# Will this change to a Trainium2 kernel pass its check?

The kernel runs 3 model parts in a row (loftr, wavlm, wan) on the 8 cores of one Trainium2 chip. It is written with Tile and Bass and kept as a source tree under src/, which a build step joins into one file. The check builds it, runs it in the instruction-level simulator with the race detector on, and compares the outputs with a reference. The source before the change passes.

## The change

~~~diff
--- a/src/common/consts.py
+++ b/src/common/consts.py
@@ -21,6 +21,7 @@
     ("vecs2", [128, 104], F32, "CK", 6848),
     ("rows2", [128, 128], BF16, "WF", 7680),
     ("eye", [128, 128], F32, "AC", 0),
+    ("zero", [128, 768], BF16, "WM", 9216),
     ("table", [128, TABLE - 128], F32, "AC", 20864),
 ]
 def table_data():
--- a/src/common/exchange.py
+++ b/src/common/exchange.py
@@ -1,15 +1,26 @@
 from contextlib import ExitStack
 from src.common.direct import send_all
 ALL = [list(range(8))]
+RING = 8
 GATHER, SCATTER, ROWS = "R p f -> S p R f", "R p S f -> S p R f", "R (S p) f -> S (R p) f"
 class Exchange:
     def __init__(self, tc):
-        self.tc, self.last = tc, None
+        self.tc, self.last, self.open, self.taken = tc, None, {}, 0
+    def settle(self, stream=None):
+        if stream in self.open:
+            cc, slot, count, sources, _ = self.open.pop(stream)
+            cc.wait_inc(slot, count, acquire_for_writing=sources, block_collective=True)
+    def _take(self, slots, stream):
+        self.settle(stream)
+        self.taken += slots
+        for other in [o for o, sends in self.open.items() if self.taken - sends[-1] > RING]:
+            self.settle(other)
     def _sends(self, pairs, stream=None, **how):
         tc = self.tc
         with ExitStack() as stack:
             if self.last is not None:
                 stack.enter_context(tc.issue_after(self.last))
+            self._take(len(pairs) + 1, stream)
             outs = [dst for dst, _ in pairs]
             cc = stack.enter_context(tc.collective(replica_groups=ALL, shared_outs=outs, sems=len(pairs) + 1, stream=stream))
             *slots, sent = cc.sems
@@ -17,27 +28,30 @@
                 cc.remote_dma_broadcast_einops(dst, src, remote_sem=got, local_sem=sent, **how)
                 for got, (dst, src) in zip(slots, pairs)
             ]
-            own = tc.nc.gpsimd.remote_dma_broadcast_local_sem_inc * len(pairs)
-            cc.wait_inc(sent, own, acquire_for_writing=[src for _, src in pairs], block_collective=True)
             for got, inc, (dst, _) in zip(slots, incs, pairs):
                 cc.wait_inc(got, inc, acquire=[dst])
+            own = tc.nc.gpsimd.remote_dma_broadcast_local_sem_inc * len(pairs)
+            self.open[stream] = (cc, sent, own, [src for _, src in pairs], self.taken - len(pairs) - 1)
             self.last = cc.last_trigger.ins
     def gather(self, *pairs, pattern=GATHER, stream=None):
         self._sends(pairs, stream=stream, repeat=pattern)
     def scatter(self, *pairs, pattern=SCATTER):
         self._sends(pairs, rearrange=pattern)
+    def after(self, arrived):
+        pool = self.tc.nc.gpsimd
+        with self.tc.issue_after(self.last):
+            gate = pool.keepalive_nop([pool.lower_ap(arrived)])
+        self.last = gate.ins
     def direct(self, outs, parcels, targets, stream):
         tc = self.tc
         with ExitStack() as stack:
             if self.last is not None:
                 stack.enter_context(tc.issue_after(self.last))
+            self._take(2, stream)
             cc = stack.enter_context(tc.collective(
                 replica_groups=ALL, shared_outs=outs, sems=2, stream=stream, alternate_barrier_sems=True))
             send_all(tc, cc, parcels, targets, outs)
-    def quiet_gather(self, dst, src, pattern, after):
-        pool = self.tc.nc.gpsimd
-        with self.tc.issue_after(self.last):
-            gate = pool.keepalive_nop([pool.lower_ap(after)])
-        self.last = gate.ins
-        self._sends([(dst, src)], stream="quiet", repeat=pattern)
+    def finish(self):
+        for stream in list(self.open):
+            self.settle(stream)
 
--- /dev/null
+++ b/src/common/root.py
@@ -0,0 +1,16 @@
+class Rows:
+    def __init__(self, nc, name, rows, dtype):
+        self.nc, self.rows = nc, rows
+        self.all = nc.dram_tensor(name, [8, rows, 768], dtype)
+    def clear(self, lane, engine, zero):
+        dst = self.all[:, :, :].rearrange("r p f -> (r p f)").rearrange("(a b f) -> a b f", a=128, f=768)
+        src = zero[:, :].unsqueeze(1).to_broadcast([128, self.rows * 8 // 128, 768])
+        lane.up(engine.dma_start(out=dst, in_=src), 16)
+        lane.holds(self.all, zero)
+    def send(self, x, src, after):
+        x.after(after)
+        x.direct([self.all[:, :, :]], lambda rank: [(self.all[rank, :, :], src[:, :])], lambda rank: [0], "root")
+    def store(self, engine, out, first=0, rows=None):
+        rows = rows or self.rows
+        engine.dma_start(out=out.rearrange("(r p) f -> r p f", p=rows), in_=self.all[:, first : first + rows, :])
+
--- a/src/loftr/layer.py
+++ b/src/loftr/layer.py
@@ -8,6 +8,7 @@
 def opening(h, s, k, t, ins):
     nc = h.nc
     with h.section("loftr_front", [*s.ring, s.small, s.rows]):
+        nc.gpsimd.memset(k["zero"][:, :], 0.0)
         nc.gpsimd.memset(t["l_qa"][:, :, :], 0.0)
         nc.gpsimd.memset(t["l_qb"][:, :, :], 0.0)
         nc.gpsimd.memset(t["l_sm"][:, :, 80:128], 0.0)
@@ -36,7 +37,7 @@
         h.dve.holds(*_names(t, "xT", "c", "sq", "rs", "n", "h", "kT", "e1", "v1", "send"), *used)
         h.dve.holds(*(k[n] for n in ("ident", "ones", "vecs")))
         h.act.holds(*_names(t, "c", "sq", "e1", "v1", "knat", "send", "n", "h"), k["vecs"], *used)
-        h.pool.holds(*_names(t, "qa", "qb", "sm"), *(k[n] for n in ("flip", "swap", "causal", "pick80", "pick64", "earlier", "every", "percore", "cols", "table", "eye")))
+        h.pool.holds(*_names(t, "qa", "qb", "sm"), *(k[n] for n in ("flip", "swap", "causal", "pick80", "pick64", "earlier", "every", "percore", "cols", "table", "eye", "zero")))
 def queries(h, k, t):
     with h.section("loftr_queries"):
         front.queries(h, k, t)
--- a/src/schedule.py
+++ b/src/schedule.py
@@ -2,6 +2,7 @@
 from src.common.arena import Arena, BF16
 from src.common.exchange import ROWS, Exchange
 from src.common.lanes import Hands, Lane
+from src.common.root import Rows
 from src.common.stream import Stream
 from src.loftr import front as loftr_front
 from src.loftr import layer as loftr
@@ -30,13 +31,14 @@
     ins = {name: v[:] for name, v in ins.items()}
     ins["table"] = nc.inline_tensor(consts.table_data(), name="table_in")[:, :]
     ins["percore"] = nc.inline_tensor(consts.per_core_data().reshape(8 * 128, consts.PER_CORE), name="percore_in")[:, :]
-    y0_all = nc.dram_tensor("y0_all", [8, 80, 768], BF16)
-    y1_all = nc.dram_tensor("y1_all", [8, 64, 768], BF16)
+    y0, y1 = Rows(nc, "y0_all", NA + NB, BF16), Rows(nc, "y1_all", NA, BF16)
     loftr.opening(h, s, k, l, ins)
-    with s.block(h, "stream_loftr", small=[s.late]):
+    with s.block(h, "stream_loftr", small=[s.late, s.bias]):
         wan_loads.mem_rows(s, n, ins)
         wan_loads.cross_columns(s, n, ins)
         wan_loads.bias_rows(s.late, nc.sync, n, ins)
+        for rows in (y0, y1):
+            rows.clear(s.bias, nc.sync, k["zero"])
     wavlm.zeros(h, k, w)
     x.scatter((l["l_got"][:, :], l["l_send"][:, :]), pattern=ROWS)
     with s.block(h, "stream_loftr_o", gate=l["l_got"]):
@@ -72,7 +74,7 @@
     wan.cond(h, k, n)
     wan.modulation(h, k, n)
     x.gather((n["n_modg"][:, :].rearrange("p (r c) -> p r c", r=8), n["n_msend"][:, :]), stream="mod")
-    x.quiet_gather(y0_all[:, :, :], l["l_ynat"][:, :], "R p f -> S R p f", w["w_xg1"][:, :, :, :])
+    y0.send(x, l["l_ynat"], w["w_xg1"][:, :, :, :])
     with s.block(h, "stream_cq0", gate=w["w_xg1"]):
         wan_loads.square(s, n, ins, "cq", range(0, 2))
     wavlm.feed_forward(h, k, w)
@@ -86,9 +88,9 @@
     wavlm.finish(h, k, w)
     wan.input_norm(h, k, n, w)
     x.gather((flat(n["n_ng"]), flat3(n["n_wn"])))
-    x.quiet_gather(
-        n["n_kv2g"][:, :, :, :, :].rearrange("p t a r c -> p (t a) r c"), flat(n["n_kvs2"], "p t a c -> p (t a) c"),
-        "R p j c -> S p j R c", n["n_ng"][:, :, :, :])
+    x.after(n["n_ng"][:, :, :, :])
+    x.gather((n["n_kv2g"][:, :, :, :, :].rearrange("p t a r c -> p (t a) r c"), flat(n["n_kvs2"], "p t a c -> p (t a) c")),
+             pattern="R p j c -> S p j R c", stream="quiet")
     wan.fold(h, n, range(3, 6))
     wan.keep_warm(h, k, 12)
     with s.block(h, "stream_cq3", gate=n["n_ng"]):
@@ -96,6 +98,7 @@
         wan_loads.square(s, n, ins, "o", range(0, 1))
     wan.queries_keys(h, k, n)
     x.gather((n["n_sg"][:, :], n["n_srow"][:, :]), pattern="R p f -> S (R p) f")
+    x.settle("quiet")
     wan.values_rope(h, k, n)
     wan.keep_warm(h, k, 6, bank=5)
     with s.block(h, "stream_co", gate=n["n_sg"]):
@@ -114,18 +117,19 @@
     with s.block(h, "stream_ffn"):
         wan_loads.feed_forward(s, n, ins)
     x.gather(*((flat(n[f"n_hg{c}"]), flat3(n[f"n_h3{c}"])) for c in range(4)))
-    x.quiet_gather(y1_all[:, :, :], w["w_ynat"][:, :], "R p f -> S R p f", n["n_hg3"][:, :, :, :])
-    y0 = outs[0]
+    y1.send(x, w["w_ynat"], n["n_hg3"][:, :, :, :])
     gate = nc.sync.keepalive_nop([nc.sync.lower_ap(n["n_hg3"][:, :, :, :])])
     with tc.issue_after(gate.ins):
-        nc.sync.dma_start(out=y0[0:512, :].rearrange("(r p) f -> r p f", p=NA), in_=y0_all[:, 0:NA, :])
-        nc.sync.dma_start(out=y0[512:640, :].rearrange("(r p) f -> r p f", p=NB), in_=y0_all[:, NA:, :])
-        nc.sync.dma_start(out=outs[1][:, :].rearrange("(r p) f -> r p f", p=NA), in_=y1_all[:, :, :])
+        y0.store(nc.sync, outs[0][0 : 8 * NA, :], 0, NA)
+        y0.store(nc.sync, outs[0][8 * NA :, :], NA, NB)
+        y1.store(nc.sync, outs[1][:, :])
     wan.keep_warm(h, k, 10)
+    wan.clear_rows(h, n)
     wan.feed_forward(h, k, n)
     x.scatter(*((flat(n[f"n_parts{c}"]), flat(n[f"n_part{c}"])) for c in range(4)))
     wan.finish(h, k, n)
-    x.gather((n["n_yall"][:, :, :], n["n_ynat"][:, :]))
+    x.direct([n["n_yall"][:, :, :]], lambda rank: [(n["n_yall"][:, rank, :], n["n_ynat"][:, :])], lambda rank: [0], "root")
+    x.finish()
     for half in range(2):
         dst = outs[2][:, half * 768 : half * 768 + 768].rearrange("(r p) f -> p r f", p=NA)
         (nc.sync, nc.scalar)[half].dma_start(out=dst, in_=n["n_yall"][half * 64 : half * 64 + 64, :, :])
--- a/src/wan/layer.py
+++ b/src/wan/layer.py
@@ -74,8 +74,7 @@
         qkv.values(h, t)
         h.pe.holds(*_names(t, "ng", "wf", "kq"), k["swap"], *h.bank[0:4], *h.bank[6:8])
         h.act.holds(t["n_v"], *h.bank[6:8])
-        h.pool.holds(*_names(t, "kq", "cs", "t1"))
-        h.dve.holds(*_names(t, "v", "cs", "t1", "t2", "rot"), *h.bank[0:4], *h.bank[6:8])
+        h.dve.holds(*_names(t, "v", "kq", "cs", "t1", "t2", "rot"), *h.bank[0:4], *h.bank[6:8])
 def self_attention(h, k, t):
     with h.section("wan_selfatt"):
         keys, rq = selfatt.scales(h, k, t)
@@ -87,6 +86,10 @@
     with h.section("wan_zeros"):
         h.pool.up(h.nc.gpsimd.memset(t["n_q2p"][:, :, 1:3, :], 0.0))
         h.pool.holds(t["n_q2p"])
+def clear_rows(h, t):
+    with h.section("wan_clear"):
+        h.pool.up(h.nc.gpsimd.memset(t["n_yall"][:, :, :], 0.0))
+        h.pool.holds(t["n_yall"])
 def token_stages(h, k, t, w):
     with h.section("wan_tokens"):
         x2b = tokens.output(h, k, t, w["w_y"][:, :, :])
--- a/src/wan/rope.py
+++ b/src/wan/rope.py
@@ -15,16 +15,14 @@
         lane.wait(pe, turned)
         lane.up(copy(t["n_cs"][:, b, :], view))
 def rotate(h, k, t, *, at, n, bank, buffer, free, table=0):
-    nc, pe, dve, pool = h.nc, h.pe, h.dve, h.pool
+    nc, pe, dve = h.nc, h.pe, h.dve
     x = t["n_kq"][:, at : at + n]
     done = pe.up(nc.tensor.matmul(bank[:, 0:n], lhsT=k["swap"][:, :], rhs=x, start=True, stop=True))
     cos, sin = (t["n_cs"][:, i, table : table + n] for i in (0, 1))
     t1, t2 = (t[name][:, buffer, 0:n] for name in ("n_t1", "n_t2"))
-    pool.wait(dve, free)
-    first = pool.up(nc.gpsimd.tensor_tensor(t1, x, cos, ALU.mult))
+    dve.wait(dve, free)
+    nc.vector.tensor_tensor(t1, x, cos, ALU.mult)
     dve.wait(pe, done)
-    dve.wait(dve, free)
     dve.then(nc.vector.tensor_tensor(t2, bank[:, 0:n], sin, ALU.mult))
-    dve.wait(pool, first)
     return dve.up(nc.vector.tensor_tensor(t["n_rot"][:, at : at + n], t1, t2, ALU.add))
 
~~~

## Review

The diff adds a memset of n_yall, a constant zero at WM 9216, and moves the first multiply of rotate from Pool to DVE. Where are n_yall, n_kq and the WM region placed and used across src/?

~~~text
$ grep -rnE 'n_yall|"yall"|"WM"|n_ynat|"n_kq"|"kq"|n_t1\b|alternate_barrier|send_all|"quiet"' src
src/wan/layer.py:66:        h.dve.holds(*_names(t, "kq", "bslot"), k["vecs2"], *h.bank[0:6])
src/wan/layer.py:75:        h.pe.holds(*_names(t, "ng", "wf", "kq"), k["swap"], *h.bank[0:4], *h.bank[6:8])
src/wan/layer.py:77:        h.pool.holds(*_names(t, "kq", "cs", "t1"))
src/wan/close.py:24:    act.up(nc.scalar.copy(t["n_ynat"][:, :], view))
src/wan/rope.py:19:    x = t["n_kq"][:, at : at + n]
src/wan/rope.py:22:    t1, t2 = (t[name][:, buffer, 0:n] for name in ("n_t1", "n_t2"))
src/wan/plan.py:13:    ("n_wckv", [128, 12, 384], BF16, "WM", 18432),
src/wan/plan.py:20:    ("n_kv2g", [128, 2, 2, 8, 192], BF16, "WM", 0),
src/wan/plan.py:21:    ("n_k2T", [128, 12, 256], BF16, "WM", 12288),
src/wan/plan.py:37:    ("n_cs", [128, 2, 768], BF16, "WM", 24576),
src/wan/plan.py:38:    ("n_kq", [128, 1792], BF16, "AC", 0),
src/wan/plan.py:41:    ("n_t1", [128, 2, 512], BF16, "AC", 9216),
src/wan/plan.py:46:    ("n_pT", [128, 4, 768], BF16, "WM", 18432),
src/wan/plan.py:68:    ("n_hid", [112, 5, 512], BF16, "WM", 18432),
src/wan/plan.py:70:    ("n_ynat", [128, 768], BF16, "AC", 3072),
src/wan/plan.py:71:    ("n_yall", [128, 8, 768], BF16, "WM", 0),
src/wan/qkv.py:42:            t["n_kq"][:, AT[slot] : AT[slot] + n], out, t["n_bslot"][:, slot : slot + 1],
src/schedule.py:128:    x.gather((n["n_yall"][:, :, :], n["n_ynat"][:, :]))
src/schedule.py:131:        (nc.sync, nc.scalar)[half].dma_start(out=dst, in_=n["n_yall"][half * 64 : half * 64 + 64, :, :])
src/common/direct.py:10:def send_all(tc, cc, parcels, targets, acquire):
src/common/exchange.py:2:from src.common.direct import send_all
src/common/exchange.py:35:                replica_groups=ALL, shared_outs=outs, sems=2, stream=stream, alternate_barrier_sems=True))
src/common/exchange.py:36:            send_all(tc, cc, parcels, targets, outs)
src/common/exchange.py:42:        self._sends([(dst, src)], stream="quiet", repeat=pattern)
src/loftr/plan.py:22:    ("l_qa", [128, 12, 128], BF16, "WM", 0),
src/loftr/plan.py:23:    ("l_qb", [128, 12, 128], BF16, "WM", 3072),
src/loftr/plan.py:30:    ("l_sm", [80, 12, 128], BF16, "WM", 6144),
~~~

The grep placed n_yall and n_kv2g both at WM offset 0, l_sm at WM 6144, and n_kq and n_ynat in AC; it printed no tile that starts at WM 9216. From those hits, which entries of src/wan/plan.py share those bytes, and does the plan say what lives when?

~~~text
$ cat -n src/wan/plan.py | sed -n '1,76p'
1	from src.common.arena import BF16, F32
2	ROWS = [
3	    ("n_wmod", [128, 12, 1152], BF16, "W1", 36864),
4	    *((f"n_wo{q}", [128, 3, 1536], BF16, "W1", 9216 * q) for q in range(4)),
5	    *((f"n_wcq{q}", [128, 3, 1536], BF16, "W1", 36864 + 9216 * q) for q in range(4)),
6	    *((f"n_wco{q}", [128, 3, 1536], BF16, "W2", 9216 * q) for q in range(4)),
7	    ("n_wup", [128, 12, 560], BF16, "W1", 0),
8	    ("n_wdown", [112, 5, 1536], BF16, "W1", 13440),
9	    *((f"n_hg{c}", [128, 8, 3, 64], BF16, "W1", 36864 + 3072 * c) for c in range(4)),
10	    *((f"n_part{c}", [128, 8, 3, 64], BF16, "W1", 49152 + 3072 * c) for c in range(4)),
11	    *((f"n_parts{c}", [128, 8, 3, 64], BF16, "W1", 61440 + 3072 * c) for c in range(4)),
12	    ("n_raw", [128, 12, 3, 256], BF16, "W1", 0),
13	    ("n_wckv", [128, 12, 384], BF16, "WM", 18432),
14	    ("n_wf", [128, 6, 6, 128], BF16, "WF", 0),
15	    ("n_mem", [128, 2, 1536], BF16, "W2", 36864),
16	    ("n_memT", [128, 12, 256], BF16, "W2", 27648),
17	    ("n_junk", [128, 1536], BF16, "AC", 33472),
18	    ("n_junk32", [128, 2, 3, 128], F32, "W2", 30720),
19	    ("n_kvs2", [128, 2, 2, 192], BF16, "W1", 18432),
20	    ("n_kv2g", [128, 2, 2, 8, 192], BF16, "WM", 0),
21	    ("n_k2T", [128, 12, 256], BF16, "WM", 12288),
22	    ("n_modg", [128, 72], F32, "CK", 15456),
23	    ("n_mods", [128, 72], F32, "CK", 15744),
24	    ("n_sc", [128, 12], BF16, "CK", 16032),
25	    ("n_mod0", [128, 12], BF16, "CK", 16064),
26	    ("n_bslot", [128, 8], F32, "CK", 16096),
27	    ("n_btmp", [128, 6], F32, "CK", 16320),
28	    ("n_msend", [128, 9], F32, "CK", 16160),
29	    ("n_gg", [128, 12], F32, "CK", 16224),
30	    ("n_r2", [128, 2], F32, "CK", 16288),
31	    ("n_bias", [12, 4, 128], BF16, "CK", 7264),
32	    ("n_bckv", [1, 384], BF16, "CK", 5152),
33	    ("n_wn", [128, 6, 64], BF16, "AC", 29888),
34	    ("n_ng", [128, 8, 6, 64], BF16, "W2", 18432),
35	    ("n_csn", [128, 12, 64], BF16, "W1", 64512),
36	    ("n_dup", [128, 12, 128], BF16, "W2", 24576),
37	    ("n_cs", [128, 2, 768], BF16, "WM", 24576),
38	    ("n_kq", [128, 1792], BF16, "AC", 0),
39	    ("n_rot", [128, 1792], BF16, "AC", 3584),
40	    ("n_sqr", [128, 2, 512], BF16, "AC", 7168),
41	    ("n_t1", [128, 2, 512], BF16, "AC", 9216),
42	    ("n_t2", [128, 2, 512], BF16, "AC", 33472),
43	    ("n_rk", [128, 512], F32, "AC", 11264),
44	    ("n_p", [128, 3, 512], BF16, "AC", 13312),
45	    ("n_v", [128, 4, 256], BF16, "AC", 16384),
46	    ("n_pT", [128, 4, 768], BF16, "WM", 18432),
47	    ("n_srow", [1, 1024], BF16, "AC", 25280),
48	    ("n_sg", [8, 1024], BF16, "AC", 31424),
49	    ("n_neg", [128, 6], F32, "AC", 23296),
50	    ("n_tot", [128, 6], F32, "AC", 23328),
51	    ("n_rq", [128, 6], F32, "AC", 23360),
52	    ("n_send", [128, 8, 2, 64], BF16, "AC", 18432),
53	    ("n_recv", [128, 8, 2, 64], BF16, "AC", 20480),
54	    ("n_mixB", [128, 4, 64], BF16, "AC", 22784),
55	    ("n_x2", [128, 12, 64], F32, "W2", 36864),
56	    ("n_x2b", [128, 12, 64], BF16, "W2", 39936),
57	    ("n_x3", [128, 12, 64], F32, "W2", 41472),
58	    ("n_x3b", [128, 12, 64], BF16, "W2", 44544),
59	    ("n_q2p", [128, 6, 4, 64], BF16, "AC", 0),
60	    ("n_p2", [128, 6, 256], BF16, "AC", 3072),
61	    ("n_pT2", [128, 12, 128], BF16, "AC", 6144),
62	    ("n_cmix", [128, 12, 64], BF16, "AC", 9216),
63	    ("n_c", [128, 12, 64], F32, "AC", 10752),
64	    ("n_sq", [128, 12, 64], BF16, "AC", 13824),
65	    ("n_n", [128, 12, 64], BF16, "AC", 15360),
66	    *((f"n_h3{c}", [128, 3, 64], BF16, "AC", 16896 + 384 * c) for c in range(4)),
67	    ("n_rs", [128, 64], F32, "AC", 22528),
68	    ("n_hid", [112, 5, 512], BF16, "WM", 18432),
69	    ("n_y", [128, 12, 64], BF16, "AC", 0),
70	    ("n_ynat", [128, 768], BF16, "AC", 3072),
71	    ("n_yall", [128, 8, 768], BF16, "WM", 0),
72	]
~~~

The plan shows n_yall and n_kv2g each as 12288 bytes from WM 0, with n_k2T starting at 12288, and it lists no lifetimes. The diff's zero therefore lies inside both ranges. From the schedule hunks, in what order do the gathers, settle points, n_kv2g readers and n_yall writers run?

~~~text
$ cat -n src/schedule.py | sed -n '60,136p'
60	    window(x, w)
61	    loftr.rows_out(h, k, l)
62	    wan.keep_warm(h, k, 10)
63	    wavlm.vector_table(h, k, w)
64	    wavlm.attention(h, k, w, l["l_y"], l["l_y"][:, :, 0:NA])
65	    with s.block(h, "stream_mod", gate=w["w_vn"], small=[s.late]):
66	        wan_loads.late_small(h, s.late, nc.sync, n, ins)
67	        wan_loads.mod_columns(s, n, ins, 0)
68	        wan_loads.mod_columns(s, n, ins, 1)
69	        wavlm_loads.ffn_loads(s, w, ins)
70	        wan_loads.slot_columns(h, s, n, ins)
71	    x.gather(*((flat(w[f"w_xg{c}"]), flat3(w[f"w_nb{c}"])) for c in range(2)))
72	    wan.cond(h, k, n)
73	    wan.modulation(h, k, n)
74	    x.gather((n["n_modg"][:, :].rearrange("p (r c) -> p r c", r=8), n["n_msend"][:, :]), stream="mod")
75	    x.quiet_gather(y0_all[:, :, :], l["l_ynat"][:, :], "R p f -> S R p f", w["w_xg1"][:, :, :, :])
76	    with s.block(h, "stream_cq0", gate=w["w_xg1"]):
77	        wan_loads.square(s, n, ins, "cq", range(0, 2))
78	    wavlm.feed_forward(h, k, w)
79	    x.scatter(*((flat(w[f"w_parts{c}"]), flat(w[f"w_part{c}"])) for c in range(2)))
80	    wan.rope_tables(h, k, n)
81	    wan.spread(h, k, n)
82	    wan.fold(h, n, range(0, 3))
83	    wan.keep_warm(h, k, 8)
84	    with s.block(h, "stream_cq2", gate=w["w_parts1"]):
85	        wan_loads.square(s, n, ins, "cq", range(2, 3))
86	    wavlm.finish(h, k, w)
87	    wan.input_norm(h, k, n, w)
88	    x.gather((flat(n["n_ng"]), flat3(n["n_wn"])))
89	    x.quiet_gather(
90	        n["n_kv2g"][:, :, :, :, :].rearrange("p t a r c -> p (t a) r c"), flat(n["n_kvs2"], "p t a c -> p (t a) c"),
91	        "R p j c -> S p j R c", n["n_ng"][:, :, :, :])
92	    wan.fold(h, n, range(3, 6))
93	    wan.keep_warm(h, k, 12)
94	    with s.block(h, "stream_cq3", gate=n["n_ng"]):
95	        wan_loads.square(s, n, ins, "cq", range(3, 4))
96	        wan_loads.square(s, n, ins, "o", range(0, 1))
97	    wan.queries_keys(h, k, n)
98	    x.gather((n["n_sg"][:, :], n["n_srow"][:, :]), pattern="R p f -> S (R p) f")
99	    wan.values_rope(h, k, n)
100	    wan.keep_warm(h, k, 6, bank=5)
101	    with s.block(h, "stream_co", gate=n["n_sg"]):
102	        wan_loads.square(s, n, ins, "o", range(1, 4))
103	        wan_loads.square(s, n, ins, "co", range(0, 1))
104	    wan.self_attention(h, k, n)
105	    x.scatter((flat(n["n_recv"]), flat(n["n_send"])))
106	    wan.normal_keys(h, k, n)
107	    wan.turn_keys(h, k, n)
108	    wan.keep_warm(h, k, 3)
109	    wan.zeros(h, n)
110	    wavlm.rows_out(h, k, w)
111	    with s.block(h, "stream_last", gate=n["n_recv"]):
112	        wan_loads.square(s, n, ins, "co", range(1, 4))
113	    wan.token_stages(h, k, n, w)
114	    with s.block(h, "stream_ffn"):
115	        wan_loads.feed_forward(s, n, ins)
116	    x.gather(*((flat(n[f"n_hg{c}"]), flat3(n[f"n_h3{c}"])) for c in range(4)))
117	    x.quiet_gather(y1_all[:, :, :], w["w_ynat"][:, :], "R p f -> S R p f", n["n_hg3"][:, :, :, :])
118	    y0 = outs[0]
119	    gate = nc.sync.keepalive_nop([nc.sync.lower_ap(n["n_hg3"][:, :, :, :])])
120	    with tc.issue_after(gate.ins):
121	        nc.sync.dma_start(out=y0[0:512, :].rearrange("(r p) f -> r p f", p=NA), in_=y0_all[:, 0:NA, :])
122	        nc.sync.dma_start(out=y0[512:640, :].rearrange("(r p) f -> r p f", p=NB), in_=y0_all[:, NA:, :])
123	        nc.sync.dma_start(out=outs[1][:, :].rearrange("(r p) f -> r p f", p=NA), in_=y1_all[:, :, :])
124	    wan.keep_warm(h, k, 10)
125	    wan.feed_forward(h, k, n)
126	    x.scatter(*((flat(n[f"n_parts{c}"]), flat(n[f"n_part{c}"])) for c in range(4)))
127	    wan.finish(h, k, n)
128	    x.gather((n["n_yall"][:, :, :], n["n_ynat"][:, :]))
129	    for half in range(2):
130	        dst = outs[2][:, half * 768 : half * 768 + 768].rearrange("(r p) f -> p r f", p=NA)
131	        (nc.sync, nc.scalar)[half].dma_start(out=dst, in_=n["n_yall"][half * 64 : half * 64 + 64, :, :])
~~~

The diff routes the y0, y1 and n_yall sends through Exchange.direct, whose send_all import the first grep located in src/common/direct.py. What does send_all signal, wait for and leave pending, and how does it use targets that name rank 0 alone?

~~~text
$ cat -n src/common/direct.py | sed -n '1,60p'
1	from concourse import mybir
2	from concourse.libnrt import PhysicalAddress, get_dma_mask_from_physical, logical_to_physical_core_id
3	NODE = 128
4	def physical(arm, rank):
5	    return logical_to_physical_core_id(arm.logical - arm.logical % 8 + rank)
6	def engines(arm, src, dst):
7	    return get_dma_mask_from_physical(physical(arm, src), physical(arm, dst))
8	def arrivals(arm, rank, targets):
9	    return sum(bin(engines(arm, s, rank)).count("1") for s in range(8) if rank in targets(s))
10	def send_all(tc, cc, parcels, targets, acquire):
11	    got, sent = cc.sems
12	    for arm in tc.SwitchCoreId([mybir.EngineType.Pool], n=NODE):
13	        rank = arm.logical % 8
14	        count = 0
15	        for to in targets(rank):
16	            pa = PhysicalAddress.from_phys(physical(arm, to), node_id=0)
17	            mask = engines(arm, rank, to)
18	            for dst, src in parcels(rank):
19	                cc.remote_dma(dst, src, remote_sem=got, local_sem=sent, pid=pa.pnc, routing_id=pa.rid, dma_engine_mask=mask)
20	                count += bin(mask).count("1")
21	        if count:
22	            cc.wait_inc(sent, count, acquire_for_writing=[src for _, src in parcels(rank)], block_collective=True)
23	        else:
24	            cc.wait_entry_barrier(synchronizes=acquire)
25	        total = arrivals(arm, rank, targets) * len(parcels(rank))
26	        if total:
27	            cc.wait_inc(got, total, acquire=acquire)
~~~

The diff's schedule hunks show the quiet send opened after the n_ng gather and settled before values_rope, and direct.py lines 21 to 27 wait per rank. Neither shows how holds, up, then, settle ordering or section work. From Lane and Arena imports in the diff, where are those defined?

~~~text
$ grep -rnE 'def |class |release|pool\(|acquire' src/common
src/common/warm.py:1:def warm(h, k, bank, count):
src/common/warm.py:6:def filler(h, k, bank):
src/common/warm.py:7:    def fill(count):
src/common/arena.py:4:def region_starts():
src/common/arena.py:11:class Arena:
src/common/arena.py:12:    def __init__(self, nc):
src/common/arena.py:17:    def place(self, name, shape, dtype, region, offset=0):
src/common/arena.py:25:    def plan(self, rows):
src/common/stream.py:4:class Stream:
src/common/stream.py:5:    def __init__(self, tc):
src/common/stream.py:11:    def block(self, h, name, gate=None, small=()):
src/common/stream.py:18:    def load(self, dst, src, holds, engine=None):
src/common/stream.py:27:    def halves(self, key, dst, w, parts=2):
src/common/stream.py:33:def weight_view(w):
src/common/lanes.py:3:class Lane:
src/common/lanes.py:4:    def __init__(self, tc, engine, name):
src/common/lanes.py:6:    def up(self, ins, by=1):
src/common/lanes.py:10:    def then(self, ins):
src/common/lanes.py:13:    def wait(self, lane, count):
src/common/lanes.py:16:    def holds(self, *tensors, at=None):
src/common/lanes.py:18:class Hands:
src/common/lanes.py:19:    def __init__(self, tc):
src/common/lanes.py:29:    def me(self, engine):
src/common/lanes.py:34:    def table(self, name):
src/common/lanes.py:37:    def section(self, name, extra=()):
src/common/consts.py:26:def table_data():
src/common/consts.py:44:def per_core_data():
src/common/consts.py:49:def first(h, k):
src/common/consts.py:52:def selectors(h, k):
src/common/consts.py:54:    def pick(name, n):
src/common/consts.py:59:def rest(h, k):
src/common/vectors.py:3:def load_rows(lane, engine, rows, vectors):
src/common/vectors.py:7:def turn(h, cols, rows, first, count, identity, bank):
src/common/direct.py:4:def physical(arm, rank):
src/common/direct.py:6:def engines(arm, src, dst):
src/common/direct.py:8:def arrivals(arm, rank, targets):
src/common/direct.py:10:def send_all(tc, cc, parcels, targets, acquire):
src/common/direct.py:22:            cc.wait_inc(sent, count, acquire_for_writing=[src for _, src in parcels(rank)], block_collective=True)
src/common/direct.py:24:            cc.wait_entry_barrier(synchronizes=acquire)
src/common/direct.py:27:            cc.wait_inc(got, total, acquire=acquire)
(67 lines in all)
~~~

The grep puts Lane and Hands in src/common/lanes.py from line 3, and Stream in stream.py. On rotate, the first DVE multiply is now issued bare, followed by then and up. What do up, then, wait and holds emit, and what does a section order?

~~~text
$ cat -n src/common/lanes.py | sed -n '1,55p'
1	from contextlib import contextmanager
2	LN_EXP, GELU = "natural_log_exp_and_others", "gelu_apprx_tanh_and_others"
3	class Lane:
4	    def __init__(self, tc, engine, name):
5	        self.e, self.sem, self.n, self.held = engine, tc.alloc_semaphore(name), 0, []
6	    def up(self, ins, by=1):
7	        ins.then_inc(self.sem, by)
8	        self.n += by
9	        return self.n
10	    def then(self, ins):
11	        self.wait(self, self.up(ins))
12	        return self.n
13	    def wait(self, lane, count):
14	        if count:
15	            self.e.wait_ge(lane.sem, count)
16	    def holds(self, *tensors, at=None):
17	        self.held.append((at, [t[:] for t in tensors]))
18	class Hands:
19	    def __init__(self, tc):
20	        self.tc, self.nc = tc, tc.nc
21	        nc = tc.nc
22	        self.pe, self.act, self.dve, self.pool = (
23	            Lane(tc, e, n) for e, n in ((nc.tensor, "pe"), (nc.scalar, "act"), (nc.vector, "dve"), (nc.gpsimd, "pool"))
24	        )
25	        self.sp = Lane(tc, nc.sync, "sp")
26	        self.lanes = [self.pe, self.act, self.dve, self.pool, self.sp]
27	        self._me = {}
28	        self.bank = [nc.alloc_psum_tensor(f"bank{i}", [128, 512]) for i in range(8)]
29	    def me(self, engine):
30	        key = str(engine.engine)
31	        if key not in self._me:
32	            self._me[key] = engine.partition_id()
33	        return self._me[key]
34	    def table(self, name):
35	        self.nc.scalar.preload_act_table_set(name)
36	    @contextmanager
37	    def section(self, name, extra=()):
38	        done = {}
39	        lanes = [*self.lanes, *extra]
40	        for lane in lanes:
41	            lane.n, lane.held = 0, []
42	        with self.tc.tile_critical(name=name, done=done):
43	            yield
44	            for lane in lanes:
45	                assert lane.n or not lane.held, f"{name}: {lane.sem} holds tensors but never counts"
46	                if lane.n:
47	                    done[(lane.sem, lane.n)] = []
48	                for at, tensors in lane.held:
49	                    done.setdefault((lane.sem, at or lane.n), []).extend(tensors)
~~~

Lane.up adds an increment and counts it, Lane.then adds a self-wait to that, and a section publishes held tensors at the count given as at, else at the lane's final count. The open hazard is the late wait_inc: which lines of the library define the collective's semaphore ring, streams, block_collective and whether wait_inc is legal after exit?

~~~text
$ grep -rnE 'block_collective|alternate_barrier_sems|acquire_for_writing|def (wait_inc|collective|remote_dma|wait_entry_barrier|__exit__)|sem_ring|_collective_sem' lib/concourse
(library or docs, not printed)
~~~

The grep pointed to lib/concourse/tile.py lines 607 to 716, which document waits, streams, alternating barrier sets and slot waits, and to open_sends.py line 656, part of a refusal message about sends not yet waited for. What do the lines of tile.py require of a wait issued late and of a slot's sharers?

~~~text
$ cat -n lib/concourse/tile.py | sed -n '596,675p'
(library or docs, not printed)
~~~

The ring's length was not shown. Which lines of tile.py fix it against RING = 8, and does wait_inc check for exit?

~~~text
$ grep -rnE 'def wait_inc|COLLECTIVE_SEM|_ring\b|ring_size|ring of|len\(self\.sems|already (closed|exited|ended)|no longer|taken (over|again)|range\([0-9]+\).*sem|n_collective|num_collective|collective_sem' lib/concourse/tile.py
(library or docs, not printed)
~~~

Line 1478 of tile.py gives collective_sem_count a default of 8, and no line shown settles an exit check in wait_inc. From the diff, the w_nb and w_part sources now stay unsettled longer. Does src/ override the ring, open other collectives, define the bias lane, and what shares those sources' bytes?

~~~text
$ grep -rnE 'tc\.collective\(|collective_sem_count|\.bias\b|\(f?"w_.*"(AC|W1)"|"w_ynat", \[|tile_critical|"l_(send|got|ynat)", \[|rebase|f"(w|l)_(nb|part)' src
src/wavlm/close.py:29:        act.holds(t[f"w_nb{c}"], at=act.up(nc.scalar.copy(t[f"w_nb{c}"][:, :, :], t["w_n"][:, 3 * c : 3 * c + 3, :])))
src/wavlm/plan.py:16:    ("w_kg", [128, 4, 6, 64], BF16, "AC", 12288),
src/wavlm/plan.py:17:    ("w_ks", [128, 6, 64], BF16, "AC", 18432),
src/wavlm/plan.py:18:    ("w_neg", [128, 6], F32, "AC", 19200),
src/wavlm/plan.py:19:    ("w_sum", [128, 6], F32, "AC", 19232),
src/wavlm/plan.py:20:    ("w_x1", [128, 6, 64], F32, "AC", 19456),
src/wavlm/plan.py:21:    ("w_x1b", [128, 6, 64], BF16, "AC", 20992),
src/wavlm/plan.py:22:    ("w_rs", [128, 64], F32, "AC", 21760),
src/wavlm/plan.py:23:    ("w_sq", [128, 6, 64], BF16, "AC", 22016),
src/wavlm/plan.py:24:    ("w_p", [128, 6, 256], BF16, "AC", 25280),
src/wavlm/plan.py:25:    ("w_pT", [128, 12, 128], BF16, "AC", 28352),
src/wavlm/plan.py:26:    ("w_c", [128, 6, 64], F32, "AC", 31424),
src/wavlm/plan.py:27:    ("w_n", [128, 6, 64], F32, "AC", 32960),
src/wavlm/plan.py:28:    *((f"w_nb{c}", [128, 3, 64], BF16, "AC", 34496 + 384 * c) for c in range(2)),
src/wavlm/plan.py:29:    ("w_hid", [128, 3, 512], BF16, "AC", 35264),
src/wavlm/plan.py:31:    *((f"w_part{c}", [128, 8, 3, 64], BF16, "W2", 6144 + 3072 * c) for c in range(2)),
src/wavlm/plan.py:32:    *((f"w_parts{c}", [128, 8, 3, 64], BF16, "W2", 12288 + 3072 * c) for c in range(2)),
src/wavlm/plan.py:33:    ("w_x2", [128, 6, 64], F32, "AC", 25280),
src/wavlm/plan.py:34:    ("w_x2b", [128, 6, 64], BF16, "AC", 26816),
src/wavlm/plan.py:35:    ("w_y", [128, 6, 64], BF16, "AC", 27584),
src/wavlm/plan.py:36:    ("w_ynat", [64, 768], BF16, "AC", 28352),
src/schedule.py:27:    s.small, s.rows, s.late, s.bias = (Lane(tc, None, n) for n in ("small", "rows", "late", "bias"))
src/schedule.py:49:    with s.block(h, "stream_wavlm", gate=l["l_pab"], small=[s.late, s.bias]):
src/schedule.py:51:        wavlm_loads.bias_loads(s.bias, nc.sync, w, ins)
src/schedule.py:71:    x.gather(*((flat(w[f"w_xg{c}"]), flat3(w[f"w_nb{c}"])) for c in range(2)))
src/schedule.py:79:    x.scatter(*((flat(w[f"w_parts{c}"]), flat(w[f"w_part{c}"])) for c in range(2)))
src/common/lanes.py:42:        with self.tc.tile_critical(name=name, done=done):
src/common/exchange.py:14:            cc = stack.enter_context(tc.collective(replica_groups=ALL, shared_outs=outs, sems=len(pairs) + 1, stream=stream))
src/common/exchange.py:34:            cc = stack.enter_context(tc.collective(
src/loftr/plan.py:26:    ("l_send", [128, 780], BF16, "AC", 19296),
src/loftr/plan.py:27:    ("l_got", [128, 780], BF16, "AC", 26496),
src/loftr/plan.py:37:    ("l_ynat", [80, 768], BF16, "AC", 23744),
~~~

The grep shows two collective sites, both in exchange.py, no ring override, and the bias lane at schedule.py line 27; w_nb, at AC 34496, lies inside n_junk at AC 33472 in src/wan/plan.py. It also shows l_send at AC 19296 overlapping w_x1. Which calls between lines 8 and 60 take slots and settle the l_send source?

~~~text
$ cat -n src/schedule.py | sed -n '8,61p'
8	from src.loftr import plan as loftr_plan
9	from src.loftr.config import NA, NB
10	from src.wan import layer as wan
11	from src.wan import loads as wan_loads
12	from src.wan import plan as wan_plan
13	from src.wavlm import layer as wavlm
14	from src.wavlm import plan as wavlm_plan
15	from src.wavlm import qkv as wavlm_loads
16	from src.wavlm.exchange import window
17	def flat(t, pattern="p a b c -> p a (b c)"):
18	    return t[:, :, :, :].rearrange(pattern)
19	def flat3(t):
20	    return t[:, :, :].rearrange("p a b -> p (a b)")
21	def run(tc, ins, outs):
22	    nc = tc.nc
23	    arena = Arena(nc)
24	    h = Hands(tc)
25	    s = Stream(tc)
26	    x = Exchange(tc)
27	    s.small, s.rows, s.late, s.bias = (Lane(tc, None, n) for n in ("small", "rows", "late", "bias"))
28	    k = arena.plan(consts.ROWS)
29	    l, w, n = arena.plan(loftr_plan.ROWS), arena.plan(wavlm_plan.ROWS), arena.plan(wan_plan.ROWS)
30	    ins = {name: v[:] for name, v in ins.items()}
31	    ins["table"] = nc.inline_tensor(consts.table_data(), name="table_in")[:, :]
32	    ins["percore"] = nc.inline_tensor(consts.per_core_data().reshape(8 * 128, consts.PER_CORE), name="percore_in")[:, :]
33	    y0_all = nc.dram_tensor("y0_all", [8, 80, 768], BF16)
34	    y1_all = nc.dram_tensor("y1_all", [8, 64, 768], BF16)
35	    loftr.opening(h, s, k, l, ins)
36	    with s.block(h, "stream_loftr", small=[s.late]):
37	        wan_loads.mem_rows(s, n, ins)
38	        wan_loads.cross_columns(s, n, ins)
39	        wan_loads.bias_rows(s.late, nc.sync, n, ins)
40	    wavlm.zeros(h, k, w)
41	    x.scatter((l["l_got"][:, :], l["l_send"][:, :]), pattern=ROWS)
42	    with s.block(h, "stream_loftr_o", gate=l["l_got"]):
43	        loftr_front.later_loads(s, l, ins, ("o", "mup"))
44	    loftr.queries(h, k, l)
45	    loftr.prefix(h, k, l)
46	    x.scatter((l["l_pab"][:, :], l["l_pre"][:, :]), pattern=ROWS)
47	    loftr.inside(h, k, l)
48	    wan.mem_columns(h, k, n)
49	    with s.block(h, "stream_wavlm", gate=l["l_pab"], small=[s.late, s.bias]):
50	        loftr_front.later_loads(s, l, ins, ("mdown",))
51	        wavlm_loads.bias_loads(s.bias, nc.sync, w, ins)
52	        wavlm_loads.loads(s, w, ins, ("k", "v", "q"))
53	        wavlm_loads.small_loads(h, s.late, nc.sync, k, w, ins)
54	        wan_loads.vector_rows(h, s.late, nc.sync, k["rows2"], ins)
55	    loftr.closing(h, k, l, n)
56	    loftr.feed_forward(h, k, l)
57	    with s.block(h, "stream_wavlm_o"):
58	        wavlm_loads.loads(s, w, ins, ("o",))
59	    wavlm.project(h, s, k, w, l["l_y"], l["l_y"][:, :, 0:NA])
60	    window(x, w)
61	    loftr.rows_out(h, k, l)
~~~

Line 46 settles l_send, but l_pre stays unsettled past loftr.closing, feed_forward, project and window, to line 71 unless window settles it; likewise w_nb stays open past wan.modulation, to line 79. Where does l_pre lie, what overlaps it, who writes n_junk, and how does window send?

~~~text
$ grep -rnE '\(f?"l_.*"(AC|W1|W2)"|"l_pre"|n_junk"|"junk"|x\.direct\(|"l_send"\]' src
src/wan/layer.py:31:        h.act.holds(*_names(t, "kv2g", "junk", "r2"))
src/wan/crosskv.py:44:        act.then(nc.scalar.activation(t["n_junk"][:, :], _rows(t, tt), ACT.Square, accum_out=t["n_r2"][:, tt : tt + 1]))
src/wan/plan.py:17:    ("n_junk", [128, 1536], BF16, "AC", 33472),
src/wavlm/exchange.py:11:    x.direct([kg[:, :, :, :], vn[:, :, :]], parcels, targets, "window")
src/schedule.py:41:    x.scatter((l["l_got"][:, :], l["l_send"][:, :]), pattern=ROWS)
src/schedule.py:46:    x.scatter((l["l_pab"][:, :], l["l_pre"][:, :]), pattern=ROWS)
src/loftr/layer.py:57:        h.act.holds(t["l_pre"], h.bank[0])
src/loftr/layer.py:58:        h.dve.holds(t["l_pre"], h.bank[1])
src/loftr/front.py:114:    out = t["l_send"][:, :].rearrange("p (b k e) -> p b k e", b=2, e=65)
src/loftr/plan.py:3:    ("l_wk", [128, 6, 768], BF16, "W1", 0),
src/loftr/plan.py:4:    ("l_wv", [128, 6, 768], BF16, "W1", 9216),
src/loftr/plan.py:5:    ("l_wq", [128, 6, 768], BF16, "W1", 18432),
src/loftr/plan.py:6:    ("l_wo", [128, 6, 768], BF16, "W1", 27648),
src/loftr/plan.py:7:    ("l_wup", [128, 6, 1536], BF16, "W1", 36864),
src/loftr/plan.py:8:    ("l_wdown", [128, 12, 768], BF16, "W1", 55296),
src/loftr/plan.py:12:    ("l_xrow", [80, 768], BF16, "AC", 1856),
src/loftr/plan.py:13:    ("l_xT", [128, 6, 80], BF16, "AC", 3392),
src/loftr/plan.py:14:    ("l_c", [128, 6, 80], F32, "AC", 4352),
src/loftr/plan.py:15:    ("l_sq", [128, 6, 80], BF16, "AC", 6272),
src/loftr/plan.py:16:    ("l_rs", [128, 80], F32, "AC", 7232),
src/loftr/plan.py:17:    ("l_n", [128, 6, 80], BF16, "AC", 7552),
src/loftr/plan.py:18:    ("l_h", [128, 6, 80], BF16, "AC", 8512),
src/loftr/plan.py:19:    ("l_kT", [128, 6, 80], BF16, "AC", 9472),
src/loftr/plan.py:20:    ("l_e1", [128, 480], F32, "AC", 10432),
src/loftr/plan.py:21:    ("l_e2", [128, 480], F32, "AC", 12352),
src/loftr/plan.py:24:    ("l_v1", [80, 12, 65], BF16, "AC", 16192),
src/loftr/plan.py:25:    ("l_knat", [80, 768], BF16, "AC", 17760),
src/loftr/plan.py:26:    ("l_send", [128, 780], BF16, "AC", 19296),
src/loftr/plan.py:27:    ("l_got", [128, 780], BF16, "AC", 26496),
src/loftr/plan.py:28:    ("l_pre", [128, 780], BF16, "AC", 28064),
src/loftr/plan.py:29:    ("l_pab", [128, 780], BF16, "AC", 29632),
src/loftr/plan.py:31:    ("l_x1", [128, 6, 80], F32, "AC", 36864),
src/loftr/plan.py:32:    ("l_mix", [80, 768], BF16, "AC", 10432),
src/loftr/plan.py:33:    ("l_mixT", [128, 6, 80], BF16, "AC", 12352),
src/loftr/plan.py:34:    ("l_x1b", [128, 6, 80], BF16, "AC", 17760),
src/loftr/plan.py:35:    ("l_hid", [128, 12, 80], BF16, "AC", 20864),
src/loftr/plan.py:36:    ("l_y", [128, 6, 80], BF16, "AC", 22784),
src/loftr/plan.py:37:    ("l_ynat", [80, 768], BF16, "AC", 23744),
src/loftr/attend.py:23:    got, pre = t["l_got"], t["l_pre"]
~~~

The last grep places l_pre at AC 28064, inside the later w_p and w_pT ranges. It shows the n_junk write in crosskv.py line 44 and window sending by x.direct on its own stream. The question for the run is whether peer arrivals and barriers order that overwrite, since its settle comes at line 71.

## Verdict

1. The change delays the executed wait for finished local broadcast sends until a later settle, sends y0, y1 and n_yall to rank 0 into cleared buffers, and moves a rotate multiply to DVE.
2. n_kvs2 (W1 18432) lies under n_wo2 (W1 9216*2 = 18432). The old wait followed the send at once. Now x.settle("quiet") stands before stream_co, which loads n_wo2; closed.
3. The ring: RING = 8 matches the default at tile.py line 1478, and the grep for an override found none. _take settles older slots before reuse; closed.
4. zero fills WM 9216 to 10752, after l_sm (6144 + 12*128*2 = 9216). n_kv2g comes much later. The s.bias lane holds zero; closed on placement.
5. Rotate: dve.then on t2 increments and waits after the first multiply on the same engine, before the add. The writers of n_kq and n_cs were not fully followed; likely covered by holds.
6. The heaviest risk is l_pre (AC 28064 to 29624). Its wait moves from line 46 to line 71, past wavlm.attention, whose w_pT starts at AC 28352. The ring does not settle it: 6 - 2 = 4. Likely the window barrier and arrivals order the overwrite; window's targets were not read, so this stays open.
7. Zero rows on ranks other than 0 likely satisfy the comparison, which was not read. Weighed together, passes is the likeliest outcome.

Forecast: passes.

## The check

~~~text
tile_stack_loftr_wavlm_wan.py: 40 modules, 2014 lines
Relative error of output 0 in the simulator: 3.018e-03
Relative error of output 1 in the simulator: 8.437e-03
Relative error of output 2 in the simulator: 8.072e-03
1 passed
~~~

## What the pass rests on

The changed kernel passed, which leaves open why. The candidate guard is x.settle("quiet"), between the send of n_kvs2 and the stream_co load of n_wo2 over its bytes. src/common/stream.py, located by the earlier grep, holds block and load: what does gate order, and what else would delay that load?

~~~text
$ cat -n src/common/stream.py | sed -n '1,40p'
1	from contextlib import contextmanager
2	from src.common.lanes import Lane
3	RING = 12
4	class Stream:
5	    def __init__(self, tc):
6	        self.tc = tc
7	        self.ring = [Lane(tc, tc.nc.sync, f"ring{i}") for i in range(RING)]
8	        self.turn = 0
9	        self.at = {}
10	    @contextmanager
11	    def block(self, h, name, gate=None, small=()):
12	        with h.section(name, [*self.ring, *small]):
13	            if gate is not None:
14	                sp = self.tc.nc.sync
15	                h.sp.up(sp.keepalive_nop([sp.lower_ap(gate[:])]))
16	                h.sp.holds(gate)
17	            yield
18	    def load(self, dst, src, holds, engine=None):
19	        lane = self.ring[self.turn % RING]
20	        self.turn += 1
21	        engine = engine or self.tc.nc.sync
22	        if lane.n:
23	            engine.wait_ge(lane.sem, lane.n)
24	        lane.up(engine.dma_start(out=dst, in_=src), 16)
25	        lane.holds(holds, at=lane.n)
26	        return lane, lane.n
27	    def halves(self, key, dst, w, parts=2):
28	        src = weight_view(w)
29	        kt = src.shape[1]
30	        for i in range(parts):
31	            rows = slice(i * kt // parts, (i + 1) * kt // parts)
32	            self.at[(*key, i)] = self.load(dst[:, rows, :], src[:, rows, :], dst)
33	def weight_view(w):
34	    return w.rearrange("(k p) n -> p k n", p=128)
~~~

stream.py line 15 gates the block on n_sg, and no line there waits for the quiet send, so what else orders n_wo2 is still open. DMA queues might, if the two broadcasts share them. Which lines of the race detector's stub and its neighbours say whether queue order alone orders a source read?

~~~text
$ grep -rnE '(queue|ring|FIFO|fifo).*(order|race)|in order|happens.before|local_sem' lib/concourse/race_detector.pyi
(library or docs, not printed)
~~~

The grep matched two local_sem_id parameters, at lines 102 and 225 of race_detector.pyi. The pages in docs/ may state a rule about queue order. Which lines there say how the race detector orders DMA reads, local slots and transfers that share a queue?

~~~text
$ grep -rnE '(race detector|RaceCondition|race_detector).*|local_sem|same (DMA )?(queue|ring|engine).*(order|FIFO)' docs
(library or docs, not printed)
~~~

The grep pointed to docs/trainium-docs/engines/05-dma-engines.md lines 423 to 425, where, for two descriptors on the same queue of the same SDMA engine, the later one's completion covers the earlier one's reading but not its writing. What conditions stand around those lines, and would the n_sg arrivals alone cover the n_kvs2 read?

~~~text
$ cat -n docs/trainium-docs/engines/05-dma-engines.md | sed -n '421,446p'
(library or docs, not printed)
~~~

Lines 425 to 427 of 05-dma-engines.md answer that a completion covers earlier reads within one queue of one engine, but advise a semaphore wait instead; whether the sends share queues was not shown. The question is whether the run reports an unordered overwrite of n_kvs2 once x.settle("quiet") is gone.

The line x.settle("quiet") executes the local completion wait for the n_kvs2 send before the stream_co block loads n_wo2, which covers the bytes of n_kvs2 at W1 18432. Without it the quiet send stays open until the slot ring forces a settle: the n_ng, quiet, n_sg and n_recv sends take 2 slots each, and the four-pair n_hg gather takes 5. At the n_hg gather 2 + 2 + 2 + 5 exceeds 8, which is after the load. The kernel should then fail with a data race between the broadcast's read of n_kvs2 and that load.

~~~diff
--- a/src/schedule.py
+++ b/src/schedule.py
@@ -98,7 +98,6 @@
         wan_loads.square(s, n, ins, "o", range(0, 1))
     wan.queries_keys(h, k, n)
     x.gather((n["n_sg"][:, :], n["n_srow"][:, :]), pattern="R p f -> S (R p) f")
-    x.settle("quiet")
     wan.values_rope(h, k, n)
     wan.keep_warm(h, k, 6, bank=5)
     with s.block(h, "stream_co", gate=n["n_sg"]):
~~~

Data race: the race detector likely raises RaceCondition on the W1 bytes from 18432, between the quiet broadcast that reads n_kvs2 and the nc.sync load that writes n_wo2.

~~~text
tile_stack_loftr_wavlm_wan.py: 40 modules, 2013 lines
E   concourse.bass_interp.WorkerRaceCondition: Worker process crashed during simulation: 1 (exit code 1), 2 (exit code 1), 3 (exit code 1), 4 (exit code 1), 5 (exit code 1), 6 (exit code 1), 7 (exit code 1), 8 (exit code 1)
E   Worker 1 raised bass_rust.RaceCondition: Single-core race (core 0)
E   WRITE(timed_kernel/n_wo2_187) without proper synchronization with prior op READ(timed_kernel/n_kvs2_218) that updates collective_3_88 to 128, but this WRITE only waited on collective_3_88 >= 112. The prior op reads the source of core 0's remote-DMA group 26: 8 of 8 directions arrived; core 0 semaphore 124: arrival value 40, this WRITE is ordered after 32; core 3 semaphore 124: arrival value 46, this WRITE is ordered after 32; core 1 semaphore 124: arrival value 46, this WRITE is ordered after 32; core 5 semaphore 124: arrival value 46, this WRITE is ordered after 32; core 7 semaphore 124: arrival value 46, this WRITE is ordered after 32; core 6 semaphore 124: arrival value 46, this WRITE is ordered after 32; core 4 semaphore 124: arrival value 46, this WRITE is ordered after 32; core 2 semaphore 124: arrival value 48, this WRITE is ordered after 32 (semaphore values counted in increments since the start of the program). The current op is SDMA packets on HWDGE queue of SP (qSPDynamicHW) engines 0,1,2,3,4,5,6,7,8,9,10,11,12,13,14,15 (#76 on engine 0).
E   Prior Instruction I-3434 :  PL RemoteDMABroadcastHostgenTriggerAnt wait:S[monotonic_249]>=R[Pool_monotonic_249_cnt] out=[dt.bfloat16@timed_kernel/n_kv2g_219_set:[[6144, 128], [1, 6144]]] in=[dt.bfloat16@timed_kernel/n_kvs2_218_set:[[768, 128], [1, 768]]] contiguous_bytes=384 remote_sem=124 remote_sem_name=collective_2_88 local_sem_update=SyncUpdate(sync_type='semaphore', id=125, ant_name='collective_3_88', update_mode='sem-add-imm', update_value=16, update_reg=None) src_stride_d=0 src_stride_i=262144 src_stride_j=384 dst_stride_s=384 dst_stride_i=262144 dst_stride_j=3072 dim_i=128 dim_j=4 dst_shared=False cce=0 cce_dtype=0 replica_group_size=8 port_peer_only=False  layer=timed_kernel
E   Current Instruction I-3648 :  SP DMACopy wait:S[DMAHOSTGEN3_88]>=32 out=[dt.bfloat16@timed_kernel/n_wo2_187_set:[[4608, 128], [1536, 3], [1, 1536]]] in=[dt.bfloat16@wan_w_o_set+1179648:[[1536, 128], [196608, 3], [1, 1536]]] queue=qSPDynamicHW mode=Copy oob_is_err=True cce_op=AluOpType.bypass single_packet=False ant_dge_precooked=True  update:S[ring1]+=16 layer=timed_kernel
E   Prior READ AP: PhysicalAccessPattern(ap=[[768, 128], [192, 4], [1, 192]], offset=0, dtype=dt.bfloat16, dynamic_ap_info=None, memref='timed_kernel/n_kvs2_218', memsetref='timed_kernel/n_kvs2_218_set', shape_register=None, bass_ap=None)
E   Current WRITE AP: PhysicalAccessPattern(ap=[[4608, 128], [1536, 3], [1, 1536]], offset=0, dtype=dt.bfloat16, dynamic_ap_info=None, memref='timed_kernel/n_wo2_187', memsetref='timed_kernel/n_wo2_187_set', shape_register=None, bass_ap=None)
E   Shadow view of prior READ:1532
E   Shadow view of current WRITE:1707
E   Prior Instruction Traceback:
E     File "test_sim_stack_loftr_wavlm_wan.py", line 1161, in test_tile_stack_loftr_wavlm_wan
E       _rtest()
E     File "test_sim_stack_loftr_wavlm_wan.py", line 867, in test_tile_stack_loftr_wavlm_wan
E       _ret = tile_stack_loftr_wavlm_wan_kernel(tc, ins, outs)
E     File "src/main.py:19, in tile_stack_loftr_wavlm_wan_kernel
E       schedule__run(tc, ins, outs)
E     File "src/schedule.py:92, in schedule__run
E       x.gather((n["n_kv2g"][:, :, :, :, :].rearrange("p t a r c -> p (t a) r c"), schedule__flat(n["n_kvs2"], "p t a c -> p (t a) c")),
E     File "src/common/exchange.py:37, in gather
E       self._sends(pairs, stream=stream, repeat=pattern)
E     File "src/common/exchange.py:28, in _sends
E       cc.remote_dma_broadcast_einops(dst, src, remote_sem=got, local_sem=sent, **how)
E     File "concourse/tile.py", line 989, in remote_dma_broadcast_einops
E     File "concourse/bass.py", line 830, in remote_dma_broadcast_einops
E   Current Instruction Traceback:
E     File "test_sim_stack_loftr_wavlm_wan.py", line 1161, in test_tile_stack_loftr_wavlm_wan
E       _rtest()
E     File "test_sim_stack_loftr_wavlm_wan.py", line 867, in test_tile_stack_loftr_wavlm_wan
E       _ret = tile_stack_loftr_wavlm_wan_kernel(tc, ins, outs)
E     File "src/main.py:19, in tile_stack_loftr_wavlm_wan_kernel
E       schedule__run(tc, ins, outs)
E     File "src/schedule.py:104, in schedule__run
E       wan_loads__square(s, n, ins, "o", range(1, 4))
E     File "src/wan/loads.py:41, in wan_loads__square
E       s.load(t[f"n_w{name}{q}"][:, :, :], src[:, 3 * q : 3 * q + 3, :], t[f"n_w{name}{q}"])
E     File "src/common/stream.py:24, in load
E       lane.up(engine.dma_start(out=dst, in_=src), 16)
E   caused by RuntimeError: in instruction I-3648: OpDebugInfo(OpDebugInfoData { op_name: None, tensorizer_id: None, filename: Some("tile_stack_loftr_wavlm_wan.py"), lineno: Some(205), bass_funcname: Some("common_stream__Stream.load"), kernel_name: Some("test_tile_stack_loftr_wavlm_wan:timed_kernel"), 
E   (The other workers' errors are in this exception's `raised`, and on stderr.)
1 failed
~~~

## Why

In src/wan/plan.py, n_kvs2 and n_wo2 both start at W1 18432. The changed src/common/exchange.py postpones the executed wait for a broadcast's local slot; x.settle("quiet") in src/schedule.py traces it for n_kvs2 ahead of the n_wo2 load. By TileCollectiveContext's docstring in lib/concourse/tile.py, Tile does not track when a send with local_sem= completes; the kernel announces its count by wait_inc, with the sources in acquire_for_writing. With that line the check passed; with only it removed, core 0 raised RaceCondition: the n_wo2 write only waited on collective_3_88 >= 112, the n_kvs2 read updates it to 128. The runs do not isolate what orders l_pre's overwrite, the rotate or the rank-0 sends.

In these runs, loading n_wo2 over that source held with an executed wait for the send traced in between, and raced when the wait came after the load.

Read before the verdict: src/wan/plan.py:1-76, src/schedule.py:60-136, src/common/direct.py:1-60, src/common/lanes.py:1-55, lib/concourse/tile.py:596-675, src/schedule.py:8-61.
